# Will this change to a Trainium2 kernel pass its check?

The kernel runs 4 model parts in a row (aimv2, gmlpb, mamba370, rnnt) on the 8 cores of one Trainium2 chip. It is written with Tile and Bass and kept as a source tree under src/, which a build step joins into one file. The check builds it, runs it in the instruction-level simulator with the race detector on, and compares the outputs with a reference. The source before the change passes.

## The change

~~~diff
--- a/src/mamba370/plan.py
+++ b/src/mamba370/plan.py
@@ -3,7 +3,7 @@
 from src.mamba370.config import DK, MYH, OUT, PACK, T, TAPS, TILES, VAL, W_O, WIDTH
 def bufs():
     sp = {f"m_sp{i}": Buf([128, TILES, MYH], F32, "m_in", "m_in") for i in range(2)}
-    return sp | vectors.bufs("mamba", 40, "a_norm", "a_oproj", "r_rec") | {
+    return sp | vectors.bufs("mamba", 40, "a_norm", "a_oproj", "r_mlp") | {
         "m_raw": Buf([128, 2, DK, WIDTH], BF16, "g_in", "g_out"),
         "m_raw_dt": Buf([128, 2, DK, MYH], BF16, "a_norm", "m_in"),
         "m_low_dt": Buf([128, DK, MYH], F32, "a_oproj", "a_mlp2", 2),
@@ -15,8 +15,8 @@
         "m_heads": Buf([128, 3, MYH], F32, "a_oproj", "m_mix"),
         "tiny_row": Buf([128, 3 * MYH], BF16, "start", "m_in"),
         "m_skip": Buf([128, 2, 128], BF16, "a_oproj", "m_mix"),
-        "m_w_o0": Buf([128, W_O[0], OUT], BF16, "m_in", "r_rec"),
-        "m_w_o1": Buf([128, W_O[1], OUT], BF16, "m_in", "r_rec"),
+        "m_w_o0": Buf([128, W_O[0], OUT], BF16, "m_in", "r_mlp"),
+        "m_w_o1": Buf([128, W_O[1], OUT], BF16, "m_in", "r_mlp"),
         "m_h_sq": Buf([128, DK, 64], BF16, "m_in", "m_in"),
         "m_rs": Buf([128, 64], F32, "m_in", "m_in"),
         "m_h": Buf([128, DK, 64], BF16, "m_in", "m_in"),
@@ -32,13 +32,13 @@
         "m_after": Buf([128, MYH, TILES, 128], BF16, "m_in", "m_mix"),
         "m_fade": Buf([128, PACK], BF16, "m_mix", "m_mix", 3),
         "m_send": Buf([128, 8, 2, 64], BF16, "m_mix", "m_out"),
-        "m_got": Buf([128, 8, 2, 64], BF16, "start", "r_rec"),
-        "m_scaled": Buf([128, 16, 64], BF16, "m_out", "r_rec"),
+        "m_got": Buf([128, 8, 2, 64], BF16, "start", "r_mlp"),
+        "m_scaled": Buf([128, 16, 64], BF16, "m_out", "r_mlp"),
         "m_sq": Buf([128, 16, 64], BF16, "m_out", "m_out"),
-        "m_rs_o": Buf([128, 64], F32, "m_out", "r_rec"),
-        "m_x": Buf([128, DK, 64], BF16, "m_mix", "r_rec"),
-        "m_y": Buf([128, 4, 64], F32, "m_out", "r_rec", 2),
+        "m_rs_o": Buf([128, 64], F32, "m_out", "r_mlp"),
+        "m_x": Buf([128, DK, 64], BF16, "m_mix", "r_mlp"),
+        "m_y": Buf([128, 4, 64], F32, "m_out", "r_mlp", 2),
         "y2T": Buf([128, OUT // 128, 64], BF16, "m_out", "end"),
-        "y2": Buf([64, OUT], BF16, "r_rec", "end"),
+        "y2": Buf([64, OUT], BF16, "r_mlp", "end"),
     }
 
--- a/src/rnnt/mlp.py
+++ b/src/rnnt/mlp.py
@@ -17,9 +17,9 @@
         if out is xb:
             norm = layer_norm(env, banks, h[:], xb[:], [env.tile(f"r_ln_{n}") for n in ("c", "sq", "rs")], DK, D)
             next(norm)
-            bg("c", "sum3")
+            bg("y2", "half1 7")
             next(norm)
-            bg("c", "sum6")
+            bg("c", "sum4")
     for _ in norm:
         pass
     for d in range(DK):
@@ -28,6 +28,8 @@
         else:
             nc.vector.tensor_scalar(out=h[:, d, :], in0=h[:, d, :], scalar1=col("g_m", d), scalar2=col("b_m", d), op0=ALU.mult, op1=ALU.add)
     up(env, prm, h, hid, [banks.tile([128, T]) for _ in range(4)])
+    bg("y2", "rows")
+    env.outbox[2].store([lambda t: t[:, :]])
     bg("c", "rows1")
     for d in range(DK):
         ps = banks.tile([128, T])
--- a/src/rnnt/recur.py
+++ b/src/rnnt/recur.py
@@ -31,8 +31,8 @@
         old = state[:]
         if i < 9:
             bg("c", f"down{i + 1}" if i < 8 else "part_sent")
-        if i > 6:
-            bg("y2", ("half1 2", "half1 5", "rows")[i - 7])
+        if i > 7:
+            bg("y2", ("half1 2", "half1 5")[i - 8])
     use(env, LOG_EXP)
     return trail
 
--- a/src/schedule.py
+++ b/src/schedule.py
@@ -66,6 +66,5 @@
                 pass
             bg.add("y2", mamba.rest())
             rnnt.recur()
-            env.outbox[2].store([lambda t: t[:, :]])
             rnnt.finish()
 
~~~

## Review

The diff moves the last y2 steps from the recurrence and the outbox[2] store from src/schedule.py into src/rnnt/mlp.py, starts the remaining y2 steps of recur one iteration later, and shifts several buffer lifetimes from r_rec to r_mlp. The first question is what the whole plan of src/mamba370/plan.py holds around those entries, and which other entries there still end or begin at a phase that the moved steps now cross.

~~~text
$ cat -n src/mamba370/plan.py | sed -n '1,46p'
1	from src.common import vectors
2	from src.common.arena import BF16, F32, Buf
3	from src.mamba370.config import DK, MYH, OUT, PACK, T, TAPS, TILES, VAL, W_O, WIDTH
4	def bufs():
5	    sp = {f"m_sp{i}": Buf([128, TILES, MYH], F32, "m_in", "m_in") for i in range(2)}
6	    return sp | vectors.bufs("mamba", 40, "a_norm", "a_oproj", "r_rec") | {
7	        "m_raw": Buf([128, 2, DK, WIDTH], BF16, "g_in", "g_out"),
8	        "m_raw_dt": Buf([128, 2, DK, MYH], BF16, "a_norm", "m_in"),
9	        "m_low_dt": Buf([128, DK, MYH], F32, "a_oproj", "a_mlp2", 2),
10	        "m_low": Buf([128, 512], F32, "g_spat", "g_out", 2),
11	        "m_w_conv": Buf([128, DK, 512], BF16, "g_spat", "m_in"),
12	        "m_w_gate": Buf([128, DK, 256], BF16, "g_spat", "m_in"),
13	        "m_w_dt": Buf([128, DK, MYH], BF16, "a_oproj", "m_in"),
14	        "m_diag": Buf([128, 4, TAPS, 128], BF16, "a_oproj", "m_in"),
15	        "m_heads": Buf([128, 3, MYH], F32, "a_oproj", "m_mix"),
16	        "tiny_row": Buf([128, 3 * MYH], BF16, "start", "m_in"),
17	        "m_skip": Buf([128, 2, 128], BF16, "a_oproj", "m_mix"),
18	        "m_w_o0": Buf([128, W_O[0], OUT], BF16, "m_in", "r_rec"),
19	        "m_w_o1": Buf([128, W_O[1], OUT], BF16, "m_in", "r_rec"),
20	        "m_h_sq": Buf([128, DK, 64], BF16, "m_in", "m_in"),
21	        "m_rs": Buf([128, 64], F32, "m_in", "m_in"),
22	        "m_h": Buf([128, DK, 64], BF16, "m_in", "m_in"),
23	        "m_h_all": Buf([128, 8, DK, 64], BF16, "start", "m_in"),
24	        "m_x_rows": Buf([64, 512], BF16, "start", "m_out"),
25	        "m_u": Buf([128, 4, 3 + T], BF16, "m_in", "m_mix"),
26	        "m_gate": Buf([128, 2, T], BF16, "m_in", "m_mix"),
27	        "m_dt": Buf([128, TILES, MYH], F32, "m_in", "m_mix"),
28	        "m_da": Buf([128, TILES, MYH], BF16, "m_in", "m_mix"),
29	        "m_run_r": Buf([128, TILES, MYH], F32, "m_in", "m_mix"),
30	        "m_cb": Buf([128, PACK], BF16, "m_in", "m_mix"),
31	        "m_vdt": Buf([128, TILES, VAL], BF16, "m_in", "m_mix"),
32	        "m_after": Buf([128, MYH, TILES, 128], BF16, "m_in", "m_mix"),
33	        "m_fade": Buf([128, PACK], BF16, "m_mix", "m_mix", 3),
34	        "m_send": Buf([128, 8, 2, 64], BF16, "m_mix", "m_out"),
35	        "m_got": Buf([128, 8, 2, 64], BF16, "start", "r_rec"),
36	        "m_scaled": Buf([128, 16, 64], BF16, "m_out", "r_rec"),
37	        "m_sq": Buf([128, 16, 64], BF16, "m_out", "m_out"),
38	        "m_rs_o": Buf([128, 64], F32, "m_out", "r_rec"),
39	        "m_x": Buf([128, DK, 64], BF16, "m_mix", "r_rec"),
40	        "m_y": Buf([128, 4, 64], F32, "m_out", "r_rec", 2),
41	        "y2T": Buf([128, OUT // 128, 64], BF16, "m_out", "end"),
42	        "y2": Buf([64, OUT], BF16, "r_rec", "end"),
43	    }
~~~

The plan shows y2 beginning at r_rec and the m_w_o, m_got, m_scaled, m_x and m_y entries ending at r_rec; y2T already runs from m_out to end. In what order do the phases stand, and which tiles elsewhere in src begin or end at r_rec, r_mlp or end?

~~~text
$ grep -rnE 'r_mlp|r_rec|"r_[a-z0-9]+", "end"|PHASES' src
src/aimv2/plan.py:26:        "w_guC": Buf([128, 2, DK, 352], BF16, "a_mlp3", "r_mlp"),
src/aimv2/plan.py:28:        "h2_c_all": Buf([128, 8, DK, 64], BF16, "start", "r_mlp"),
src/aimv2/plan.py:55:            b[f"y0_{part}{half}"] = Buf([n, 512], BF16, "g_in" if part == "ab" else "r_in", "end")
src/schedule.py:20:STAGES = "start a_norm a_qkv a_att a_oproj a_mlp a_mlp2 a_mlp3 a_down g_in g_spat g_out m_in m_mix m_out r_in r_rec r_mlp end".split()
src/mamba370/plan.py:6:    return sp | vectors.bufs("mamba", 40, "a_norm", "a_oproj", "r_rec") | {
src/mamba370/plan.py:18:        "m_w_o0": Buf([128, W_O[0], OUT], BF16, "m_in", "r_rec"),
src/mamba370/plan.py:19:        "m_w_o1": Buf([128, W_O[1], OUT], BF16, "m_in", "r_rec"),
src/mamba370/plan.py:35:        "m_got": Buf([128, 8, 2, 64], BF16, "start", "r_rec"),
src/mamba370/plan.py:36:        "m_scaled": Buf([128, 16, 64], BF16, "m_out", "r_rec"),
src/mamba370/plan.py:38:        "m_rs_o": Buf([128, 64], F32, "m_out", "r_rec"),
src/mamba370/plan.py:39:        "m_x": Buf([128, DK, 64], BF16, "m_mix", "r_rec"),
src/mamba370/plan.py:40:        "m_y": Buf([128, 4, 64], F32, "m_out", "r_rec", 2),
src/mamba370/plan.py:42:        "y2": Buf([64, OUT], BF16, "r_rec", "end"),
src/rnnt/plan.py:5:    b = vectors.bufs("rnnt", 32, "a_norm", "r_in", "end")
src/rnnt/plan.py:6:    for key, k, n, born, dies in (("w_in", DK, 1536, "m_in", "r_in"), ("w_back", DK, 1536, "m_mix", "r_rec"), ("w_o", DK, D, "m_out", "end"), ("w_mup", DK, HID, "m_out", "end"), ("w_mdown", HT, D, "m_out", "end")):
src/rnnt/plan.py:9:        b[f"r_{key}"] = Buf([128, DK, SEQS], F32, "r_rec", "r_rec", 2)
src/rnnt/plan.py:11:        b[f"r_drive_{gate}"] = Buf([128, 2, STEPS, DK, SEQS], BF16, "r_in", "r_rec")
src/rnnt/plan.py:14:        "r_h0T": Buf([128, DK, SEQS], BF16, "r_in", "r_rec"),
src/rnnt/plan.py:15:        "r_trail": Buf([128, DK, STEPS, SEQS], BF16, "r_rec", "end"),
src/rnnt/plan.py:16:        "r_x": Buf([128, DK, T], F32, "r_mlp", "end"),
src/rnnt/plan.py:17:        "r_xb": Buf([128, DK, T], BF16, "r_mlp", "r_mlp"),
src/rnnt/plan.py:18:        "r_h": Buf([128, DK, T], BF16, "r_mlp", "r_mlp"),
src/rnnt/plan.py:19:        "r_hid": Buf([128, HT, T], BF16, "r_mlp", "end"),
src/rnnt/plan.py:20:        "r_ln_c": Buf([128, DK, T], BF16, "r_mlp", "r_mlp"),
src/rnnt/plan.py:21:        "r_ln_sq": Buf([128, DK, T], BF16, "r_mlp", "r_mlp"),
src/rnnt/plan.py:22:        "r_ln_rs": Buf([128, T], F32, "r_mlp", "r_mlp"),
src/rnnt/plan.py:23:        "y3T": Buf([128, DK, T], BF16, "r_mlp", "end"),
src/rnnt/plan.py:24:        "y3": Buf([T, D], BF16, "r_mlp", "end"),
~~~

The stage order at src/schedule.py line 20 puts r_rec before r_mlp, and src/rnnt/plan.py lines 16 to 24 start r_x, r_xb, r_h, r_hid and others at r_mlp, beside the extended y2 inputs. How are the y2 and c background streams and the outboxes arranged in the whole schedule?

~~~text
$ cat -n src/schedule.py | sed -n '1,75p'
1	from itertools import chain, zip_longest
2	from concourse import mybir
3	from src.aimv2 import plan as aimv2_plan
4	from src.aimv2.emit import boxes
5	from src.aimv2.stages import Aimv2
6	from src.common import consts, vectors
7	from src.common.background import Background, warm
8	from src.common.env import Env
9	from src.common.exchange import Exchange
10	from src.common.pipeline import Pipeline
11	from src.common.sends import Outbox
12	from src.common.stream import Stream
13	from src.gmlpb import plan as gmlpb_plan
14	from src.gmlpb.stages import Gmlpb
15	from src.mamba370 import plan as mamba_plan
16	from src.mamba370.stages import Mamba
17	from src.rnnt import plan as rnnt_plan
18	from src.rnnt.stages import Rnnt
19	E = mybir.EngineType
20	STAGES = "start a_norm a_qkv a_att a_oproj a_mlp a_mlp2 a_mlp3 a_down g_in g_spat g_out m_in m_mix m_out r_in r_rec r_mlp end".split()
21	REMOTE = "got_ab got_c h2_ab part_got0 part_got1 g_side_all g_got h2_c_all m_h_all m_x_rows m_got sums_c".split()
22	def run(tc, ins, outs):
23	    bufs = consts.BUFS | aimv2_plan.bufs() | gmlpb_plan.bufs() | mamba_plan.bufs() | rnnt_plan.bufs()
24	    with Env(tc, ins, outs, STAGES, bufs) as env:
25	        env.stream, env.background, env.pipeline = Stream(env), Background(), Pipeline(env)
26	        env.y0_boxes, env.outbox = boxes(env), {i: Outbox(env, f"y{i}", outs[i][:, :]) for i in (1, 2, 3)}
27	        bg = env.background
28	        env.exchange = Exchange(env, REMOTE, [o.box for o in (*env.y0_boxes.values(), *env.outbox.values())], 20)
29	        with env.exchange.open(), tc.manual_schedule(engines={E.PE, E.Activation, E.DVE, E.SP, E.Pool}):
30	            vectors.clear_rows(env, ("aimv2", "gmlpb", "mamba", "rnnt", "long_row", "short_row", "tiny_row"))
31	            env.consts = consts.Consts(env)
32	            aimv2, gmlpb, mamba, rnnt = Aimv2(env), Gmlpb(env), Mamba(env), Rnnt(env)
33	            aimv2.attend(gmlpb.prm.load_early, lambda: [layer.prm.load_small() for layer in (gmlpb, mamba, rnnt)])
34	            gmlpb.prm.gains((5, 6, 7))
35	            aimv2.cross()
36	            stores = list(gmlpb.prm.turn_pos(range(4), (4, 5, 6, 7)))
37	            for keep in stores + list(gmlpb.prm.turn_pos((4, 5), (4, 5))):
38	                keep()
39	            gmlpb.prm.vec.turn(6)
40	            for half in (1, 0):
41	                gmlpb.prm.load_in(half)
42	            aimv2.tp.load_up()
43	            bg.add("rest", aimv2.rest())
44	            early = mamba.prm.prepare(3)
45	            aimv2.feed_forward({0: lambda: next(early), 10: lambda: next(early)})
46	            gmlpb.prm.load_out()
47	            gmlpb.norm()
48	            gmlpb.project()
49	            mamba.prm.load()
50	            gmlpb.spatial(lambda: mamba.prm.fold("conv", slice(0, 512)))
51	            gmlpb.finish(lambda: mamba.prm.fold("gate", slice(512, 768)))
52	            mamba.enter(gmlpb.rows)
53	            aimv2.tp.load_down()
54	            rnnt.prm.fetch("w_in")
55	            bg("c", "silu1")
56	            mamba.scan()
57	            rnnt.prm.fetch("w_back")
58	            bg("c", "silu2")
59	            gmlpb.emit()
60	            aimv2.first_rows()
61	            bg.finish("rest")
62	            mamba.finish()
63	            rnnt.prm.fetch("w_o")
64	            stores = chain(*(box.thirds() for box in (env.y0_boxes["ab", 0], env.y0_boxes["ab", 1], env.outbox[1])))
65	            for _ in zip_longest(rnnt.prm.fetch_slowly("w_mup", "w_mdown"), stores):
66	                pass
67	            bg.add("y2", mamba.rest())
68	            rnnt.recur()
69	            env.outbox[2].store([lambda t: t[:, :]])
70	            rnnt.finish()
~~~

So the moved steps cross one boundary. The diff takes half1 7 and rows through the y2 stream in src/rnnt/mlp.py: what does each engine do between the moved steps, and where do the r_mlp tiles get written?

~~~text
$ cat -n src/rnnt/mlp.py | sed -n '1,75p'
1	from src.common.arena import BF16
2	from src.common.env import ACT, ALU
3	from src.common.norms import layer_norm
4	from src.common.tokens import seq_parts
5	from src.rnnt.config import D, DK, HT, T
6	def mlp(env, prm, trail):
7	    nc, col, banks, bg = env.nc, prm.vec.col, env.banks([0, 1, 2, 3]), env.background
8	    x, xb, h, hid, y3T = (env.tile(n) for n in ("r_x", "r_xb", "r_h", "r_hid", "y3T"))
9	    flat = trail[:].rearrange("p k i j -> p k (i j)")
10	    ps = banks.tile([128, DK, T])
11	    for d in range(DK):
12	        for k in range(DK):
13	            nc.tensor.matmul(ps[:, d, :], prm.w_o[:, k, 128 * d : 128 * d + 128], flat[:, k, :], start=k == 0, stop=k == DK - 1)
14	    for out in (xb, x):
15	        for d in range(DK):
16	            nc.vector.scalar_tensor_tensor(out=out[:, d, :], in0=ps[:, d, :], scalar=col("b_o", d), in1=env.y2T[:, d, :T], op0=ALU.add, op1=ALU.add)
17	        if out is xb:
18	            norm = layer_norm(env, banks, h[:], xb[:], [env.tile(f"r_ln_{n}") for n in ("c", "sq", "rs")], DK, D)
19	            next(norm)
20	            bg("c", "sum3")
21	            next(norm)
22	            bg("c", "sum6")
23	    for _ in norm:
24	        pass
25	    for d in range(DK):
26	        if d % 2:
27	            nc.scalar.activation(out=h[:, d, :], in_=h[:, d, :], func=ACT.Identity, scale=col("g_m", d), bias=col("b_m", d))
28	        else:
29	            nc.vector.tensor_scalar(out=h[:, d, :], in0=h[:, d, :], scalar1=col("g_m", d), scalar2=col("b_m", d), op0=ALU.mult, op1=ALU.add)
30	    up(env, prm, h, hid, [banks.tile([128, T]) for _ in range(4)])
31	    bg("c", "rows1")
32	    for d in range(DK):
33	        ps = banks.tile([128, T])
34	        for k in range(HT):
35	            nc.tensor.matmul(ps[:], prm.w_mdown[:, k, 128 * d : 128 * d + 128], hid[:, k, :], start=k == 0, stop=k == HT - 1)
36	        nc.vector.scalar_tensor_tensor(out=y3T[:, d, :], in0=ps[:], scalar=col("b_mdown", d), in1=x[:, d, :], op0=ALU.add, op1=ALU.add)
37	    return y3T
38	def up(env, prm, h, hid, tiles):
39	    nc, col = env.nc, prm.vec.col
40	    def product(m):
41	        def run(ps):
42	            for k in range(DK):
43	                ins = nc.tensor.matmul(ps[:], prm.w_mup[:, k, 128 * m : 128 * m + 128], h[:, k, :], start=k == 0, stop=k == DK - 1)
44	            return ins
45	        return run
46	    def copy(m):
47	        if m % 2:
48	            return lambda eng, ps: eng.activation(out=hid[:, m, :], in_=ps[:], func=ACT.Relu, bias=col("b_mup", m))
49	        return lambda eng, ps: eng.tensor_scalar(out=hid[:, m, :], in0=ps[:], scalar1=col("b_mup", m), scalar2=0.0, op0=ALU.add, op1=ALU.max)
50	    env.pipeline.run("mup", tiles, [(("dve", "act")[m % 2], product(m), copy(m)) for m in range(HT)], [h, hid, prm.w_mup, prm.vec.cols])
51	def emit(env, y3T, aside):
52	    nc, ps, y = env.nc, env.bank(0, [T, DK, 128], BF16), env.tile("y3")
53	    for d in range(DK):
54	        nc.tensor.transpose(out=ps[:, d, :], in_=y3T[:, d, :], identity=env.consts.ident[:])
55	    nc.vector.tensor_copy(out=y[:], in_=ps[:].rearrange("p k d -> p (k d)"))
56	    parts = seq_parts(y)
57	    env.outbox[3].send(parts, own=False)
58	    env.outbox[3].store([], parts)
59	    aside()
60	    env.outbox[3].store([lambda t: t[:, :].rearrange("(i s) d -> i s d", s=48)[:, 6:, :]])
~~~

The reads show that the xb loop at src/rnnt/mlp.py lines 14 to 16 takes y2T[:, d, :T] before the new half1 7 step, and the old code finished rows in recur first. The name mamba.rest at src/schedule.py line 67 and the step labels lead to the output code: at which step is each part of y2T written, and which banks do these steps take?

~~~text
$ cat -n src/mamba370/out.py | sed -n '1,75p'
1	from src.common.arena import BF16
2	from src.common.env import ALU
3	from src.common.norms import rms_scale
4	from src.common.tables import LOG_EXP, use
5	from src.common.tokens import A, seq_parts
6	from src.mamba370.config import DK, INNER, OUT
7	KT = INNER // 128
8	class OutProj:
9	    def __init__(self, env, prm, got, x):
10	        self.env, self.prm, self.x, self.y2T = env, prm, x, env.tile("y2T")
11	        sq, self.rs = env.tile("m_sq"), env.tile("m_rs_o")
12	        flat, self.scaled = got[:].rearrange("p r c n -> p (r c) n"), env.tile("m_scaled")
13	        use(env, LOG_EXP)
14	        gains = prm.vec.cols[:, prm.vec.base["g_o"] : prm.vec.base["g_o"] + KT]
15	        env.nc.vector.tensor_tensor(out=self.scaled[:], in0=flat, in1=gains.unsqueeze(2).to_broadcast([128, KT, A]), op=ALU.mult)
16	        rms_scale(env, env.bank(0, [128, A])[:], sq[:], self.rs[:], flat, KT, INNER)
17	    def half(self, j):
18	        nc, ps, y = self.env.nc, self.env.bank(1 if j == 0 else 7, [128, DK, A]), self.env.tile("m_y")
19	        for d in range(DK):
20	            at = 128 * (DK * j + d)
21	            for k in range(KT):
22	                nc.tensor.matmul(ps[:, d, :], self.prm.w_o[k][:, at : at + 128], self.scaled[:, k, :], start=k == 0, stop=k == KT - 1)
23	                if k % 8 == 7:
24	                    yield f"half{j} {2 * d + k // 8}"
25	        ins = nc.vector.tensor_tensor(out=y[:], in0=ps[:], in1=self.rs[:].unsqueeze(1).to_broadcast([128, DK, A]), op=ALU.mult)
26	        if j == 0:
27	            self.env.stream.hold(ins)
28	        nc.vector.tensor_tensor(out=self.y2T[:, DK * j : DK * j + DK, :], in0=y[:], in1=self.x[:], op=ALU.add)
29	def emit(env, y2T):
30	    nc, ps, y = env.nc, env.bank(7, [A, OUT // 128, 128], BF16), env.tile("y2")
31	    for d in range(OUT // 128):
32	        nc.tensor.transpose(out=ps[:, d, :], in_=y2T[:, d, :], identity=env.consts.ident[:])
33	    nc.scalar.copy(out=y[:], in_=ps[:].rearrange("p k d -> p (k d)"))
34	    env.outbox[2].send(seq_parts(y))
~~~

The diff's second moved place is the loop in src/rnnt/recur.py: which banks does the recurrence hold, and what does the y2 stream reach at i of 7, 8 and 9 before and after the change?

~~~text
$ cat -n src/rnnt/recur.py | sed -n '1,45p'
1	from src.common.env import ACT, ALU
2	from src.common.tables import LOG_EXP, SIGMOID, use
3	from src.rnnt.config import DK, SEQS, STEPS
4	def recur(env, prm, drive):
5	    nc, trail, bg = env.nc, env.tile("r_trail"), env.background
6	    use(env, SIGMOID)
7	    old = prm.h0T[:]
8	    for i in range(STEPS):
9	        prev = prm.h0T[:] if i == 0 else trail[:, :, i - 1, :]
10	        at = slice(SEQS * i, SEQS * i + SEQS)
11	        back = {}
12	        for gate, g0, bank in (("r", 0, 1), ("n", 8, 0), ("z", 4, 3)):
13	            ps = env.bank(bank, [128, DK, SEQS])
14	            back[gate] = ps[:]
15	            if gate != "n":
16	                for j in range(2):
17	                    nc.tensor.matmul(ps[:], env.consts.ident[:], drive[gate][:, j, i], start=j == 0, stop=False)
18	            for g in range(DK):
19	                for k in range(DK):
20	                    nc.tensor.matmul(ps[:, g, :], prm.w_back[:, k, 128 * (g0 + g) : 128 * (g0 + g) + 128], prev[:, k, :], start=gate == "n" and g == k == 0, stop=g == k == DK - 1)
21	        r, n, z, d, state = (env.tile(f"r_{k}") for k in ("r", "n", "z", "d", "state"))
22	        nc.scalar.activation(out=r[:], in_=back["r"], func=ACT.Sigmoid)
23	        nc.vector.tensor_tensor(out=n[:], in0=back["n"], in1=r[:], op=ALU.mult)
24	        nc.vector.tensor_tensor(out=n[:], in0=n[:], in1=drive["n"][:, :, at], op=ALU.add)
25	        nc.scalar.activation(out=n[:], in_=n[:], func=ACT.Tanh)
26	        nc.scalar.activation(out=z[:], in_=back["z"], func=ACT.Sigmoid)
27	        nc.vector.tensor_tensor(out=d[:], in0=old, in1=n[:], op=ALU.subtract)
28	        nc.vector.tensor_tensor(out=d[:], in0=d[:], in1=z[:], op=ALU.mult)
29	        nc.vector.tensor_tensor(out=trail[:, :, i, :], in0=d[:], in1=n[:], op=ALU.add)
30	        nc.vector.tensor_tensor(out=state[:], in0=d[:], in1=n[:], op=ALU.add)
31	        old = state[:]
32	        if i < 9:
33	            bg("c", f"down{i + 1}" if i < 8 else "part_sent")
34	        if i > 6:
35	            bg("y2", ("half1 2", "half1 5", "rows")[i - 7])
36	    use(env, LOG_EXP)
37	    return trail
~~~

The mlp hunk also swaps sum3 and sum6 of the c stream for a y2 step and sum4, and rows1 follows. Where in src are y2T, the labels sum, rows, half1 and the bank choices set, and which stages mention y2T besides mlp.py?

~~~text
$ grep -rnE 'y2T|half1|half\{|sum\{|"rows|rows1|sum[0-9]|\.banks\(|env\.bank\(|^(T|D|DK|SEQS|STEPS|OUT|HT)\b|, T = |enter\("' src
src/aimv2/stages.py:62:        yield "rows"
src/aimv2/stages.py:75:            yield f"rows{half}"
src/aimv2/config.py:2:T, D, DK = 1280, 1024, 8
src/aimv2/norm_in.py:12:        self.env, self.qkv, self.banks, self.ps = env, qkv, env.banks([0, 1, 6, 7]), {}
src/aimv2/norm_in.py:72:    ps = env.bank(bank, [128, DK, rows], BF16)
src/aimv2/mlp.py:33:        env, nc, banks = self.env, self.env.nc, self.env.banks([0, 1, 2])
src/aimv2/mlp.py:57:        accs = [env.bank(b, [128, 2, 2, N]) for b in banks]
src/aimv2/mlp_tp.py:24:            ps = [env.bank(b, [128, CORES, C]) for b in ((4, 5) if m else (6, 7))]
src/aimv2/mlp_tp.py:31:        banks, part = env.banks([4, 5]), env.tile("part_c")
src/aimv2/mlp_tp.py:41:        ps = env.bank(4, [128, DK, C])
src/aimv2/mlp_tp.py:44:            yield f"sum{r + 1}"
src/aimv2/attention.py:16:        self.s, st = env.bank(self.s_bank, [128, 1536]), env.tile("att_s")
src/aimv2/attention.py:26:        nc, self.ps = self.env.nc, [self.env.bank(b, [128, 8, 128], BF16) for b in self.t_banks]
src/aimv2/qkv.py:8:        self.banks = env.banks([2, 3, 4, 5])
src/aimv2/qkv.py:29:        nc, ps = self.env.nc, self.env.bank(bank, [128, 4, E])
src/aimv2/qkv.py:47:        self.banks = self.env.banks([7, 6])
src/aimv2/emit.py:7:    ps, y = env.bank(bank, [n, 4, 128], BF16), env.tile(f"y0_{part}{half}")
src/aimv2/oproj.py:8:        ps = env.bank(banks[j], [128, HALF, n])
src/aimv2/oproj.py:23:    total = env.bank(bank, [128, n])
src/aimv2/oproj.py:41:    total = env.bank(bank, [128, n])
src/common/rows.py:5:    ps = env.bank(bank, [p, n])
src/common/vectors.py:21:        ps = self.env.bank(bank, [128, 128], BF16)
src/common/background.py:23:    ps = env.bank(bank, [128, 512])
src/gmlpb/params.py:29:            ps = env.bank(bank, [128, T], BF16)
src/gmlpb/stages.py:16:        for step, _ in enumerate(layer_norm(env, env.banks([0, 1]), h[:], env.y0T[:, :DK, :], tmp, DK, D)):
src/gmlpb/config.py:1:T, D, DK = 768, 512, 4
src/gmlpb/project.py:9:        ps, cut = env.bank(j, [N, 512]), slice(512 * j, 512 * j + 512)
src/gmlpb/project.py:31:    tiles = [env.bank(b, [P, N]) for b in banks]
src/gmlpb/out.py:5:    nc, y1T, prod, ps = env.nc, env.tile("y1T"), env.tile("g_prod"), env.bank(0, [128, DK, N])
src/gmlpb/out.py:16:    nc, y1, ps = env.nc, env.tile("y1"), env.bank(bank, [N, DK, 128], BF16)
src/gmlpb/spatial.py:17:            ps, cut = env.bank(2 * h + j, [m, CORES, n]), slice(s0, s0 + CORES * n)
src/mamba370/stages.py:35:        p.banks = env.banks([0, 1])
src/mamba370/stages.py:51:        self.env.y2T = self.out.y2T
src/mamba370/stages.py:54:        emit(self.env, self.env.y2T)
src/mamba370/stages.py:55:        yield "rows"
src/mamba370/mix.py:15:            ps, n = self.env.bank(6 + b % 2, [128, T]), T - 128 * b
src/mamba370/mix.py:24:            ps = self.env.bank(b % 2, [128, 2, 128], BF16)
src/mamba370/mix.py:48:        accs = [env.bank(c, [128, T]) for c in range(2)]
src/mamba370/config.py:1:T, D, DK = 512, 512, 4
src/mamba370/norm_in.py:7:    rms_scale(env, env.bank(1, [128, A])[:], sq[:], rs[:], y1T, DK, D)
(69 lines in all)
~~~

src/mamba370/out.py lines 17 to 34 show half 0 writing y2T chunks 0 to DK-1 and half 1 the next DK chunks, in bank 7, while mlp uses banks 0 to 3. The open hazards are the y2 send and store order against the other outboxes, arena room, and the c stream. How do Outbox.send and store queue, count and wait?

~~~text
$ cat -n src/common/sends.py | sed -n '1,75p'
1	from concourse import mybir
2	from concourse.replica_groups import get_cc_xor_peer_info
3	from src.common.arena import BF16
4	from src.common.exchange import ARMS, POOL
5	from src.common.tokens import CORES
6	SP = mybir.EngineType.SP
7	INCS = sum(get_cc_xor_peer_info(r, r).peer_dma_mask.bit_count() for r in range(1, CORES))
8	class Outbox:
9	    def __init__(self, env, name, out):
10	        self.env, self.out = env, out
11	        self.box = env.nc.dram_tensor(f"outbox_{name}", list(out.shape), BF16)
12	    def send(self, parts, own=True):
13	        env, box, x = self.env, self.box, self.env.exchange
14	        sem = x.sem()
15	        for arm in env.tc.SwitchCoreId([POOL], n=ARMS):
16	            rank = arm.logical % CORES
17	            for rows, view in parts:
18	                if rank:
19	                    x.point(arm.logical, rank, view(box, rank), rows, sem)
20	                elif own:
21	                    env.nc.gpsimd.dma_start(out=view(box, 0), in_=rows)
22	            if rank == 0:
23	                x.cc.wait_inc(sem, INCS * len(parts), acquire=[box[:, :]])
24	    def thirds(self):
25	        n = self.out.shape[0] // 3
26	        for i in range(3):
27	            self.store([lambda t: t[n * i : n * i + n, :]])
28	            yield
29	    def store(self, views, rows=()):
30	        for arm in self.env.tc.SwitchCoreId([SP], n=ARMS):
31	            if arm.logical % CORES == 0:
32	                for src, view in rows:
33	                    self.env.nc.sync.dma_start(out=view(self.out, 0), in_=src)
34	                for view in views:
35	                    self.env.nc.sync.dma_start(out=view(self.out), in_=view(self.box))
~~~

The bank and y2T hazards turn on out.py and mlp.py, and the c stream label rows1 comes from src/aimv2/stages.py line 75. Which banks do the c steps of the generator in that file use?

~~~text
$ cat -n src/aimv2/stages.py | sed -n '40,85p'
40	                self.mlp.load_up(2, (1,))
41	                self.mlp.load_down(0)
42	        self.xT["c"] = own_xT(env, "c", own["c"], 3)
43	        self.vec.turn(4)
44	    def cross(self):
45	        env = self.env
46	        self.x2, self.h2, sent = normed(env, products(env, "ab", self.w_o, self.got, (0, 1)), self.xT["ab"], self.vec, 2)
47	        env.exchange.swap(self.h2[:, 1], self.h2[:, 0])
48	        env.stream.hold(sent)
49	        self.mlp.load_down(1)
50	        env.background.add("c", in_background(env, self.qkv, self.mix["c"], (8, 9)))
51	        env.background.add("c", self.rest_of_c())
52	    def feed_forward(self, aside):
53	        self.env.y0T = self.mlp.run(self.h2, self.x2, aside)
54	        self.env.stream.hold(self.mlp.sent)
55	    def first_rows(self):
56	        self.env.y0_rows = rows(self.env, "ab", self.env.y0T, 0, 3)
57	    def rest(self):
58	        env = self.env
59	        yield from self.mlp.project(1, (4, 5))
60	        send(env, "ab", env.y0_rows, 0)
61	        send(env, "ab", rows(env, "ab", env.y0T, 1, 7), 1)
62	        yield "rows"
63	    def rest_of_c(self):
64	        env, got = self.env, self.env.exchange.tiles["got_c"]
65	        env.exchange.broadcast(got[:], self.mix["c"][:], rearrange="R p S k -> S p R k")
66	        yield "sent"
67	        ps = []
68	        for half in products(env, "c", self.w_o, got, (6, 7)):
69	            ps.append(half)
70	            yield f"oproj{len(ps)}"
71	        x2, h2 = yield from normed_aside(env, ps, self.xT["c"], self.vec, 6)
72	        yield from self.tp.run(x2, h2)
73	        for half in range(2):
74	            send(env, "c", rows(env, "c", self.tp.y0T, half, 5), half)
75	            yield f"rows{half}"
76	        store_c(env)
~~~

Extended lifetimes in the diff make the mamba entries live beside the r_mlp entries of src/rnnt/plan.py, and Buf is imported from src/common/arena.py. How are offsets chosen there from the first and last stages, what is the size limit, and what happens when two entries meet?

~~~text
$ cat -n src/common/arena.py | sed -n '1,75p'
1	from dataclasses import dataclass
2	from math import prod
3	from concourse import mybir
4	BF16, F32 = mybir.dt.bfloat16, mybir.dt.float32
5	LIMIT, BANK = 208 * 1024, 2048
6	@dataclass
7	class Buf:
8	    shape: list
9	    dtype: object
10	    born: str
11	    dies: str
12	    slots: int = 1
13	    @property
14	    def bytes(self):
15	        size = prod(self.shape[1:]) * (2 if self.dtype == BF16 else 4)
16	        return (size + 31) // 32 * 32 * self.slots
17	def first_fit(bufs, stages, key):
18	    at, done = {}, []
19	    for name, b in sorted(bufs.items(), key=key):
20	        lo, hi = stages.index(b.born), stages.index(b.dies)
21	        assert lo <= hi, name
22	        off = 0
23	        for o, size, l, h in sorted(done):
24	            if l <= hi and lo <= h and o < off + b.bytes and off < o + size:
25	                off = o + size
26	        at[name] = off
27	        done.append((off, b.bytes, lo, hi))
28	    return max(o + s for o, s, _, _ in done), at
29	def place(bufs, stages):
30	    span = lambda b: stages.index(b.dies) - stages.index(b.born) + 1
31	    keys = [lambda kv: (-kv[1].bytes, kv[0]), lambda kv: (-kv[1].bytes * span(kv[1]), kv[0]), lambda kv: (-span(kv[1]), -kv[1].bytes, kv[0])]
32	    keys += [lambda kv: (kv[1].bytes < 4096, -span(kv[1]), -kv[1].bytes, kv[0]), lambda kv: (kv[1].bytes < 8192, stages.index(kv[1].born), -kv[1].bytes, kv[0])]
33	    keys += [lambda kv, e=e: (-kv[1].bytes * span(kv[1]) ** e, kv[0]) for e in (0.25, 0.5, 0.75, 1.5, 2.0)]
34	    keys += [lambda kv, b=b: (kv[1].bytes < b, stages.index(kv[1].born), -kv[1].bytes, kv[0]) for b in (2048, 4096, 11000, 16000)]
35	    keys += [lambda kv, b=b: (kv[1].bytes < b, stages.index(kv[1].dies), -kv[1].bytes, kv[0]) for b in (2048, 4096, 8192, 11000, 16000)]
36	    top, at = min((first_fit(bufs, stages, k) for k in keys), key=lambda r: r[0])
37	    assert top <= LIMIT, f"SBUF plan needs {top} of {LIMIT} bytes"
38	    return at
39	class Arena:
40	    def __init__(self, env, stages, bufs):
41	        self.bufs, self.at, self.count = bufs, place(bufs, stages), {}
42	        self.sbuf, self.psum = env.pool("arena"), env.psum_pool("banks")
43	    def tile(self, name, shape=None):
44	        b, n = self.bufs[name], self.count.get(name, 0)
45	        self.count[name] = n + 1
46	        off = self.at[name] + b.bytes // b.slots * (n % b.slots)
47	        return self.sbuf.tile(list(shape or b.shape), b.dtype, offset=off, name=f"{name}_{n}")
48	    def bank(self, i, shape, dtype=F32):
49	        n = self.count[i] = self.count.get(i, 0) + 1
50	        return self.psum.tile(list(shape), dtype, offset=BANK * i, name=f"bank{i}_{n}")
51	class Banks:
52	    def __init__(self, arena, banks):
53	        self.arena, self.banks, self.n = arena, list(banks), 0
54	    def tile(self, shape, dtype=F32):
55	        self.n += 1
56	        return self.arena.bank(self.banks[(self.n - 1) % len(self.banks)], shape, dtype)
~~~

first_fit keeps two entries with a common stage apart, and Outbox.send queues on Pool and its store on SP. The c stream from stages.py line 64 uses banks 6 and 7 for oproj, and bank 5 for rows. The open points are stream order and labels: who starts half 0, and where does each generator yield?

~~~text
$ grep -rnE 'bg\(|bg\.|background\.|yield f?"|yield from|warm\(|\.store\(|\.send\(|^class Background|    def (__call__|step|finish|add|run)|for label|while |next\(gen|StopIter|^T, D|^STEPS|SEQS =|mlp\(env|recur\(env' src
src/aimv2/stages.py:50:        env.background.add("c", in_background(env, self.qkv, self.mix["c"], (8, 9)))
src/aimv2/stages.py:51:        env.background.add("c", self.rest_of_c())
src/aimv2/stages.py:59:        yield from self.mlp.project(1, (4, 5))
src/aimv2/stages.py:62:        yield "rows"
src/aimv2/stages.py:66:        yield "sent"
src/aimv2/stages.py:70:            yield f"oproj{len(ps)}"
src/aimv2/stages.py:71:        x2, h2 = yield from normed_aside(env, ps, self.xT["c"], self.vec, 6)
src/aimv2/stages.py:72:        yield from self.tp.run(x2, h2)
src/aimv2/stages.py:75:            yield f"rows{half}"
src/aimv2/config.py:2:T, D, DK = 1280, 1024, 8
src/aimv2/norm_in.py:42:    def run(self, before_last):
src/aimv2/norm_in.py:45:        warm(env, 5, 5)
src/aimv2/norm_in.py:51:                self.store(n - 1)
src/aimv2/norm_in.py:57:                warm(env, (5, 9, 3)[n], 5)
src/aimv2/norm_in.py:59:                qkv.store()
src/aimv2/norm_in.py:61:        self.store(pairs - 1)
src/aimv2/norm_in.py:63:        qkv.store()
src/aimv2/mlp.py:14:    yield f"{name}a"
src/aimv2/mlp.py:32:    def run(self, h2, x2, aside):
src/aimv2/mlp.py:49:        while next(steps) != "swap":
src/aimv2/mlp.py:61:            yield f"products{m}"
src/aimv2/mlp.py:70:        yield "swap"
src/aimv2/mlp.py:72:        yield "sum"
src/aimv2/mlp_tp.py:17:    def run(self, x2, h2):
src/aimv2/mlp_tp.py:21:        yield "h2_sent"
src/aimv2/mlp_tp.py:29:                        yield f"up{4 * m + 2 * j + k // 4 + 1}"
src/aimv2/mlp_tp.py:30:            yield from silu_times(env, hid[:n, m, :], env.tile("act_c")[:n], *(p[:n].rearrange("p r c -> p (r c)") for p in ps), name=f"silu{m}")
src/aimv2/mlp_tp.py:37:            yield f"down{d + 1}"
src/aimv2/mlp_tp.py:40:        yield "part_sent"
src/aimv2/mlp_tp.py:44:            yield f"sum{r + 1}"
src/aimv2/mlp_tp.py:46:        yield "y0"
src/aimv2/attention.py:78:        yield f"scores{i}"
src/aimv2/attention.py:80:        yield f"exp{i}"
src/aimv2/attention.py:82:        yield f"turn{i}"
src/aimv2/attention.py:86:        yield f"values{i}"
src/aimv2/attention.py:89:        yield f"head{i}"
src/aimv2/qkv.py:50:        self.store()
src/aimv2/emit.py:17:    env.y0_boxes[part, half].send([(y[at : at + n, :], lambda out, r, n=n, base=base: out[base + n * r : base + n * r + n, :]) for at, n, base in places])
src/aimv2/emit.py:20:        env.y0_boxes["c", half].store([lambda t: t[:, :]])
src/aimv2/oproj.py:40:    yield "x2"
(87 lines in all)
~~~

The changed label sum4 replaces sum3 and sum6 in the diff, and the earlier grep put the yield of sum{r + 1} at src/aimv2/mlp_tp.py line 44, with a bank 4 tile at line 41. Does the label sum4 exist, and which banks do the down and sum steps hold?

~~~text
$ cat -n src/aimv2/mlp_tp.py | sed -n '1,60p'
1	from concourse import bass
2	from src.aimv2.config import DK, TP, TP_TILES
3	from src.aimv2.mlp import silu_times
4	from src.common.env import ALU
5	from src.common.tokens import C, CORES
6	class MlpTp:
7	    def __init__(self, env):
8	        self.env = env
9	    def load_up(self):
10	        env, ins, cols = self.env, self.env.ins, bass.ds(self.env.pid * TP, TP)
11	        self.w = env.tile("w_guC")
12	        env.stream.weights(self.w, *((self.w[:, j], ins[f"aimv2_w_{key}"][:, cols].rearrange("(k p) h -> p k h", p=128)) for j, key in enumerate(("gate", "up"))))
13	    def load_down(self):
14	        env, self.w_dn = self.env, self.env.tile("w_dnC")
15	        for m, (h0, n) in enumerate(TP_TILES):
16	            env.stream.load(self.w_dn[:n, m, :], env.ins["aimv2_w_down"][bass.ds(env.pid * TP + h0, n), :])
17	    def run(self, x2, h2):
18	        env, nc = self.env, self.env.nc
19	        all_h2, sums = (env.exchange.tiles[n] for n in ("h2_c_all", "sums_c"))
20	        env.exchange.broadcast(all_h2[:], h2[:], repeat="R p k n -> S p R k n")
21	        yield "h2_sent"
22	        hid = env.tile("hid_c")
23	        for m, (h0, n) in enumerate(TP_TILES):
24	            ps = [env.bank(b, [128, CORES, C]) for b in ((4, 5) if m else (6, 7))]
25	            for j in range(2):
26	                for k in range(DK):
27	                    nc.tensor.matmul(ps[j][:n], self.w[:, j, k, h0 : h0 + n], all_h2[:, :, k, :], start=k == 0, stop=k == DK - 1)
28	                    if k % 4 == 3:
29	                        yield f"up{4 * m + 2 * j + k // 4 + 1}"
30	            yield from silu_times(env, hid[:n, m, :], env.tile("act_c")[:n], *(p[:n].rearrange("p r c -> p (r c)") for p in ps), name=f"silu{m}")
31	        banks, part = env.banks([4, 5]), env.tile("part_c")
32	        for d in range(DK):
33	            ps = banks.tile([128, CORES, C])
34	            for m, (_, n) in enumerate(TP_TILES):
35	                nc.tensor.matmul(ps[:], self.w_dn[:n, m, 128 * d : 128 * d + 128], hid[:n, m, :], start=m == 0, stop=m == 2)
36	            nc.scalar.copy(out=part[:, :, d, :], in_=ps[:])
37	            yield f"down{d + 1}"
38	        self.y0T = env.tile("y0T_c")
39	        env.exchange.broadcast(sums[:], part[:], rearrange="R p S d n -> S p R d n")
40	        yield "part_sent"
41	        ps = env.bank(4, [128, DK, C])
42	        for r in range(CORES):
43	            nc.tensor.matmul(ps[:], env.consts.ident[:], sums[:, r], start=r == 0, stop=r == CORES - 1)
44	            yield f"sum{r + 1}"
45	        nc.vector.tensor_tensor(out=self.y0T[:], in0=ps[:], in1=x2[:], op=ALU.add)
46	        yield "y0"
~~~

The label sum4 exists: mlp_tp.py line 44 yields sum{r + 1} after each matmul over CORES, with the sum held in bank 4 from line 41. The part of the list printed did not show the rnnt and mamba callers, so who starts half 0 stays unread.

## Verdict

1. The change runs half1 2 and half1 5 one recurrence step later, half1 7 inside layer_norm, and rows plus the outbox[2] store after up; the mamba tiles now last to r_mlp.
2. y2T read: mlp.py line 16 reads chunks 0 to DK-1, formerly after all of y2T was written. out.py line 28 writes these in half 0; half1 2 in recur lies past half 0's end, so the reads follow their write. Half 1 writes the other chunks. Closed.
3. PSUM: half 1 and emit use bank 7 (out.py 18, 30), mlp banks 0 to 3, c down and sums 4 and 5, c rows 5. Closed on these lines.
4. Labels: half1 7 comes from d = 3, k = 15; sum4 from mlp_tp.py 44. Pool order: rows1 still follows the y2 send, and sum4 stops before the c sends, so the order stays y2, c, y3. Closed as far as read; the wait in exchange.py was not read.
5. Memory weighs most: the mamba weights and work tiles now live beside r_x and r_xb. arena.py lines 23 to 25 keep entries with a common stage apart, so sharing is closed. Room under LIMIT was not summed; w_back, the drives and the gate tiles end at r_rec, so it likely fits, but this is open.
6. Pipeline.run's semaphores and the SP queue's waits were not read; likely harmless. Outcome: passes.

Forecast: passes.

## The check

~~~text
tile_stack_aimv2_gmlpb_mamba370_rnnt.py: 51 modules, 1813 lines
Relative error of output 0 in the simulator: 3.546e-03
Relative error of output 1 in the simulator: 5.654e-03
Relative error of output 2 in the simulator: 7.376e-03
Relative error of output 3 in the simulator: 8.683e-03
1 passed
~~~

## What the pass rests on

The check passed, so the open points on room and semaphores came out harmless. Safety may rest most on the mamba lifetimes in plan.py or on half 0 being done before mlp reads y2T. The env.y2T assignment was printed at src/mamba370/stages.py line 51: what stands around it, and which tiles does the y2 generator take at which step?

~~~text
$ cat -n src/mamba370/stages.py | sed -n '30,60p'
30	        d.by_row()
31	        for c in (2, 3, 0, 1):
32	            conv(env, prm, p.u, c)
33	        d.later()
34	        m = Mix(env, prm, p, d)
35	        p.banks = env.banks([0, 1])
36	        for c in (4, 5):
37	            p.channels(c)
38	        m.pairs()
39	        m.exponents(0)
40	        m.values()
41	        m.exponents(1)
42	        m.heads()
43	        self.got = env.exchange.tiles["m_got"]
44	        env.exchange.broadcast(self.got[:], m.send[:], rearrange="R p S c n -> S p R c n")
45	        env.stream.hold(m.sent)
46	        self.x = own_columns(env, self.rows, 6)
47	    def finish(self):
48	        self.out = OutProj(self.env, self.prm, self.got, self.x)
49	        for _ in self.out.half(0):
50	            pass
51	        self.env.y2T = self.out.y2T
52	    def rest(self):
53	        yield from self.out.half(1)
54	        emit(self.env, self.env.y2T)
55	        yield "rows"
~~~

stages.py lines 47 to 51 finish all of half 0 before rest is added, so the y2T reads rest on nothing the change touched; rest takes m_y in half 1 and y2 in emit. The earlier grep put the r_mlp tiles in src/rnnt/plan.py: what lifetimes do they have beside the m_w_o and m_scaled lifetimes?

~~~text
$ cat -n src/rnnt/plan.py | sed -n '1,30p'
1	from src.common import vectors
2	from src.common.arena import BF16, F32, Buf
3	from src.rnnt.config import D, DK, HID, HT, SEQS, STEPS, T
4	def bufs():
5	    b = vectors.bufs("rnnt", 32, "a_norm", "r_in", "end")
6	    for key, k, n, born, dies in (("w_in", DK, 1536, "m_in", "r_in"), ("w_back", DK, 1536, "m_mix", "r_rec"), ("w_o", DK, D, "m_out", "end"), ("w_mup", DK, HID, "m_out", "end"), ("w_mdown", HT, D, "m_out", "end")):
7	        b[f"r_{key}"] = Buf([128, k, n], BF16, born, dies)
8	    for key in ("state", "r", "z", "n", "d"):
9	        b[f"r_{key}"] = Buf([128, DK, SEQS], F32, "r_rec", "r_rec", 2)
10	    for gate in "rz":
11	        b[f"r_drive_{gate}"] = Buf([128, 2, STEPS, DK, SEQS], BF16, "r_in", "r_rec")
12	    return b | {
13	        "r_h0": Buf([SEQS, D], BF16, "a_norm", "r_in"),
14	        "r_h0T": Buf([128, DK, SEQS], BF16, "r_in", "r_rec"),
15	        "r_trail": Buf([128, DK, STEPS, SEQS], BF16, "r_rec", "end"),
16	        "r_x": Buf([128, DK, T], F32, "r_mlp", "end"),
17	        "r_xb": Buf([128, DK, T], BF16, "r_mlp", "r_mlp"),
18	        "r_h": Buf([128, DK, T], BF16, "r_mlp", "r_mlp"),
19	        "r_hid": Buf([128, HT, T], BF16, "r_mlp", "end"),
20	        "r_ln_c": Buf([128, DK, T], BF16, "r_mlp", "r_mlp"),
21	        "r_ln_sq": Buf([128, DK, T], BF16, "r_mlp", "r_mlp"),
22	        "r_ln_rs": Buf([128, T], F32, "r_mlp", "r_mlp"),
23	        "y3T": Buf([128, DK, T], BF16, "r_mlp", "end"),
24	        "y3": Buf([T, D], BF16, "r_mlp", "end"),
25	    }
~~~

The r_mlp tiles of src/rnnt/plan.py lines 16 to 24 share the stage r_mlp with the extended m_w_o entries, so first_fit keeps them on separate bytes. The bank choice in half 1 may matter: recur uses banks 0, 1 and 3, mlp takes 0 to 3. Which banks do the other rnnt places take, and where does the y2 stream move?

~~~text
$ grep -rnE 'bank[s]?\(|bg\(|bg\.|rows\(|mlp\(|recur\(|add\(' src/rnnt
src/rnnt/drive.py:6:        ps = env.bank(bank, [128, DK, T])
src/rnnt/params.py:30:        self.h0T, ps = env.tile("r_h0T"), env.bank(2, [128, DK, SEQS], BF16)
src/rnnt/stages.py:8:    def recur(self):
src/rnnt/stages.py:10:        self.trail = recur(self.env, self.prm, drive(self.env, self.prm))
src/rnnt/stages.py:12:        y3T = mlp(self.env, self.prm, self.trail)
src/rnnt/recur.py:4:def recur(env, prm, drive):
src/rnnt/recur.py:13:            ps = env.bank(bank, [128, DK, SEQS])
src/rnnt/recur.py:33:            bg("c", f"down{i + 1}" if i < 8 else "part_sent")
src/rnnt/recur.py:35:            bg("y2", ("half1 2", "half1 5")[i - 8])
src/rnnt/mlp.py:6:def mlp(env, prm, trail):
src/rnnt/mlp.py:7:    nc, col, banks, bg = env.nc, prm.vec.col, env.banks([0, 1, 2, 3]), env.background
src/rnnt/mlp.py:20:            bg("y2", "half1 7")
src/rnnt/mlp.py:22:            bg("c", "sum4")
src/rnnt/mlp.py:31:    bg("y2", "rows")
src/rnnt/mlp.py:33:    bg("c", "rows1")
src/rnnt/mlp.py:54:    nc, ps, y = env.nc, env.bank(0, [T, DK, 128], BF16), env.tile("y3")
~~~

The bank choice of half 1 is the likely place to break, and bank tiles come from psum.tile with a fixed offset at src/common/arena.py line 50. How is a tile slot at an offset awaited and released in lib/concourse: does a new tile wait for the last use of an older one?

~~~text
$ grep -rnE 'waiting for tile slot|def release|last_use|auto_release|offset=|overlap' lib/concourse
(library or docs, not printed)
~~~

The greps show bank 2 for h0T at rnnt/params.py line 30, while src/rnnt/plan.py has drive tiles for r and z but none for n. Which bank holds the n drive, read in recur.py line 24, until the recurrence ends, per src/rnnt/drive.py?

~~~text
$ cat -n src/rnnt/drive.py | sed -n '1,40p'
1	from src.common.env import ALU
2	from src.rnnt.config import DK, STEPS, T
3	def drive(env, prm):
4	    nc, out = env.nc, {}
5	    for gate, g0, bank in (("r", 0, 1), ("n", 8, 2), ("z", 4, 3)):
6	        ps = env.bank(bank, [128, DK, T])
7	        for g in range(DK):
8	            cut = slice(128 * (g0 + g), 128 * (g0 + g) + 128)
9	            for k in range(DK):
10	                nc.tensor.matmul(ps[:, g, :], prm.w_in[:, k, cut], env.y2T[:, k, :T], start=k == 0, stop=False)
11	            nc.tensor.matmul(ps[:, g, :], prm.b_in[:, cut], env.consts.pick[:, 3, :T], start=False, stop=True)
12	        if gate == "n":
13	            out[gate] = ps
14	            continue
15	        part = out[gate] = env.tile(f"r_drive_{gate}")
16	        by_step = ps[:].rearrange("p k (i j) -> p i k j", i=STEPS)
17	        nc.scalar.copy(out=part[:, 0], in_=by_step)
18	        nc.vector.tensor_tensor(out=part[:, 1], in0=by_step, in1=part[:, 0], op=ALU.subtract)
19	    return out
~~~

drive.py lines 5 to 14 keep the n drive in bank 2 through the recurrence, apart from half 1's bank 7. The mlp list of banks 0 to 3 lies apart from bank 7, where half 1 stays open from recur until rows. Does the kernel still run when mlp takes bank 7 in place of bank 3?

The changed kernel holds the half 1 tile of src/mamba370/out.py line 18 open in bank 7 across layer_norm and up, because the DVE read at line 25 is now emitted by rows, after up. The guard is that mlp takes banks 0 to 3. With bank 7 in its list, the four tiles handed to up include bank 7; that tile waits for the release of the half 1 tile, whose last reader stands on DVE behind the copies of up. Tile's scheduler should find the cycle and refuse the build as a deadlock on tile slots.

~~~diff
--- a/src/rnnt/mlp.py
+++ b/src/rnnt/mlp.py
@@ -4,7 +4,7 @@
 from src.common.tokens import seq_parts
 from src.rnnt.config import D, DK, HT, T
 def mlp(env, prm, trail):
-    nc, col, banks, bg = env.nc, prm.vec.col, env.banks([0, 1, 2, 3]), env.background
+    nc, col, banks, bg = env.nc, prm.vec.col, env.banks([0, 1, 2, 7]), env.background
     x, xb, h, hid, y3T = (env.tile(n) for n in ("r_x", "r_xb", "r_h", "r_hid", "y3T"))
     flat = trail[:].rearrange("p k i j -> p k (i j)")
     ps = banks.tile([128, DK, T])
~~~

Likely a deadlock at the build: Tile's scheduler should report a wait for a tile slot in bank 7, since a matmul of mlp waits for the half 1 tile whose DVE reader comes later. No core should run.

~~~text
tile_stack_aimv2_gmlpb_mamba370_rnnt.py: 51 modules, 1813 lines
E   concourse.bass_interp.DeadlockException: Deadlock detected!
E   Tile bank7_28_5359 (needed by I-6525, InstRemoteWaitInc from src/common/pipeline.py:9) is waiting for a slot of tag 'offset=14336 bytes=2048 bufs=1 align_bytes=32' of pool 'banks' (bufs=1); all of that tag's slots are held by bank7_27_5166.
E   If the tiles on a line above must be live at the same time, raise bufs= for their tag or give some of them another tag.
E   If tiles on the same bytes must be live at the same time, give one of them other bytes, for example with offset= or a larger ring window.
Core 0 deadlocked waiting for tile slot bank7_28_5359 (space=PSUM, bytes=262144, tag=Some("offset=14336 bytes=2048 bufs=1 align_bytes=32_banks_98")) in I-6525
(cores stuck: [0]; every core's waits and its program are in check.log)
1 failed
~~~

## Why

In the changed kernel the half 1 tile of src/mamba370/out.py is open in bank 7 from recur on; its DVE read follows the yield of half1 7, so bg("y2", "rows") emits it, after up in src/rnnt/mlp.py. mlp itself takes banks 0 to 3. With bank 7 in place of bank 3, Tile's scheduler stopped the build: bank7_28_5359, needed by an instruction from src/common/pipeline.py:9, waited for the slot held by bank7_27_5166. No run isolates the longer lifetimes in plan.py, or bank 7 in mlp under the earlier order. In these runs mlp on banks 0 to 3, apart from half 1's bank 7, held before and after the change; mlp with bank 7 in its list, while half 1's last read stood after up, failed.

Read before the verdict: src/mamba370/plan.py:1-46, src/schedule.py:1-75, src/rnnt/mlp.py:1-75, src/mamba370/out.py:1-75, src/rnnt/recur.py:1-45, src/common/sends.py:1-75, src/aimv2/stages.py:40-85, src/common/arena.py:1-75, src/aimv2/mlp_tp.py:1-60.
